# Will this change to a Trainium2 kernel pass its check?

The kernel runs 3 model parts in a row (w2v, aftf, olmo1) on the 8 cores of one Trainium2 chip. It is written with Tile and Bass and kept as a source tree under src/, which a build step joins into one file. The check builds it, runs it in the instruction-level simulator with the race detector on, and compares the outputs with a reference. The source before the change passes.

## The change

~~~diff
--- a/src/aftf/enter.py
+++ b/src/aftf/enter.py
@@ -8,7 +8,7 @@
     with section(K, "enter_aftf") as s:
         ready = norms.mean_var(s, nc, sc)
         s.dve.wait(norms.rstd(s, nc, sc, EPS, a["power"][0:64, 0:1], ready))
-        s.dve.tick(norms.normalize(nc, a["zg2"][:, :], x[:, :], sc))
+        s.pool.wait(s.dve.tick(norms.normalize(nc, a["zg2"][:, :], x[:, :], sc)))
         s.pool.tick(nc.gpsimd.tensor_tensor(out=a["xC"][:, :], in0=x[:, :], in1=a["bo2"][:, :], op=ALU.add))
         s.last(s.dve, x, a["zg2"], a["stg2"])
         s.last(s.pool, x, a["xC"], a["bo2"], a["power"])
--- a/src/aftf/plan.py
+++ b/src/aftf/plan.py
@@ -3,9 +3,9 @@
 PLAN = {
     "pos": (42 * KB, (128, 4, 512), BF16, 6, 9),
     "nearT": (156 * KB + 256, (128, 1280), BF16, 0, 10),
-    "wq2": (22 * KB, (128, 8, 128), BF16, 8, 10),
-    "wk2": (24 * KB, (128, 8, 128), BF16, 8, 10),
-    "wv2": (20 * KB, (128, 8, 128), BF16, 8, 10),
+    "wq2": (22 * KB, (128, 8, 128), BF16, 6, 10),
+    "wk2": (24 * KB, (128, 8, 128), BF16, 6, 10),
+    "wv2": (20 * KB, (128, 8, 128), BF16, 6, 10),
     "wup2": (26 * KB, (128, 8, 512), BF16, 8, 14),
     "wdn2": (34 * KB, (128, 4, 1024), BF16, 8, 14),
     "wo2": (70 * KB, (128, 8, 1024), BF16, 8, 12),
@@ -30,7 +30,7 @@
     "bo2": (199 * KB, (64, 1024), BF16, 5, 8),
     "bd2": (201 * KB, (64, 1024), BF16, 5, 15),
     "vec2": (197 * KB + 160, (128, 40), F32, 0, 15),
-    "rows2": (32 * KB + 256, (1, 4992), BF16, 1, 7),
+    "rows2": (32 * KB + 256, (1, 4992), BF16, 0, 5),
     "stg2": (197 * KB + 512, (128, 3, 16), F32, 4, 15),
     "negmax": (198 * KB + 512, (128, 8), F32, 0, 10),
     "bkrow": (198 * KB + 128, (1, 128), BF16, 0, 10),
--- a/src/olmo1/plan.py
+++ b/src/olmo1/plan.py
@@ -1,7 +1,7 @@
 from src.common.types import BF16, F32
 KB = 1024
 AT = {"gate00": 0, "gate01": 8, "up00": 46, "up01": 54, "gate10": 16, "gate11": 86, "up10": 8, "up11": 54}
-SPAN = {"gate00": (3, 15), "up00": (3, 15), "gate01": (3, 12), "up01": (3, 11), "gate10": (13, 16), "up10": (13, 16), "gate11": (13, 16), "up11": (12, 16)}
+SPAN = {"gate00": (3, 15), "up00": (3, 15), "gate01": (3, 6), "up01": (3, 6), "gate10": (13, 16), "up10": (8, 16), "gate11": (13, 16), "up11": (8, 16)}
 DOWN = {"dn00": (70, 13), "dn01": (78, 13), "dn10": (165, 16), "dn11": (26, 16)}
 PLAN = {
     **{n: (o * KB, (128, 8, 512), BF16, *SPAN[n]) for n, o in AT.items()},
--- a/src/schedule.py
+++ b/src/schedule.py
@@ -29,7 +29,7 @@
     load.entered(K)
     consts.make(K)
     qkv.zeros(K)
-    load_(K, "late_rows", load.late_rows(K))
+    load_(K, "late_rows", load.late_rows(K) + aftf_load.rows(K))
     K.read_rank()
     with exchange.round_of(K, 6, "h0_1", "mixA_d", "mixB_d", "hA_d", "pA_d0", "pA_d1"):
         w2v_enter.rows_first(K)
@@ -38,46 +38,47 @@
         rest = qkv.Rest(K, load.project(K) + load.kept(K) + load.after(K) + load.up(K))
         attend.steps(K, both, 12, rest, head=lambda s: w2v_enter.tiles(K, s))
         scatter(K, "mixA_d", "mixA_s")
-        attend.steps(K, both, 5, rest, kept=attend.FLIPS)
-        project.matmuls(K, A, aftf_load.rows(K) + olmo1_load.gate_up(K, "up00"))
+        attend.steps(K, both, 5, rest, kept=attend.FLIPS, loads=olmo1_load.gate_up(K, "up00", "up01"))
+        project.matmuls(K, A, olmo1_load.gate_up(K, "gate00", "gate01"))
         project.statistics(K, A)
+        aftf_load.columns(K)
         project.norm(K, A)
         project.columns(K, A)
         gather(K, "hA_d", "hA_s")
         project.bias(K, A)
-        attend.steps(K, both, 7, rest)
+        attend.steps(K, both, 7)
         tables.load(K, ACTF.Gelu_apprx_tanh)
-        mlp.run(K, A, range(4), loads=load.down(K) + olmo1_load.vectors(K) + aftf_load.positions(K) + olmo1_load.gate_up(K, "up01"))
-        mlp.run(K, A, downs=range(4))
+        olmo1_load.cast(K)
+        fold = olmo1_fold.Fold(K, 0)
+        olmo1_fold.steps(K, fold)
+        mlp.run(K, A, range(4), loads=load.down(K) + aftf_load.positions(K) + aftf_load.early(K) + aftf_load.after(K))
+        mlp.run(K, A, downs=range(4), dve=False)
         scatter(K, "pA_d0", "pA_s0")
-        mlp.run(K, A, downs=range(4, 8))
+        mlp.run(K, A, downs=range(4, 8), dve=False)
         pA = scatter(K, "pA_d1", "pA_s1", later=True)
         attend.steps(K, both, 4)
-        aftf_load.columns(K)
         pA()
         scatter(K, "mixB_d", "mixB_s")
     with exchange.round_of(K, 5, "x1_d", "hB_d", "mix2_d", "h2_d0", "h2_d1"):
-        finish.run(K, A, ("stg2", 0), aftf_load.early(K) + aftf_load.after(K))
+        finish.run(K, A, ("stg2", 0), olmo1_load.gate_up(K, "up11", "up10"))
         enter.run(K, a["yA"])
         project.columns(K, aftf_groups.ENTER)
         x1 = gather(K, "x1_d", "x1_s", later=True)
         project.matmuls(K, B)
         near.weigh(K)
         project.statistics(K, B)
+        near.flip(K)
         project.norm(K, B)
         project.columns(K, B)
-        near.flip(K)
-        olmo1_load.cast(K)
         x1()
         gather(K, "hB_d", "hB_s")
         project.bias(K, B)
-        warm.run(K, 5)
-        mix.run(K, aftf_load.late(K) + olmo1_load.gate_up(K, "gate00"))
+        mix.run(K, aftf_load.late(K))
         scatter(K, "mix2_d", "mix2_s")
-        fold = olmo1_fold.Fold(K, 0)
+        fold = olmo1_fold.Fold(K, 1)
         olmo1_fold.steps(K, fold, 8)
         mlp.run(K, B, (0, 1))
-        project.matmuls(K, P, aftf_load.mlp(K) + olmo1_load.gate_up(K, "gate01"))
+        project.matmuls(K, P, aftf_load.mlp(K))
         project.statistics(K, P)
         project.norm(K, P)
         mlp.run(K, B, (2,))
@@ -85,11 +86,10 @@
             project.columns(K, p)
             gather(K, p.hd, p.h)
         project.bias(K, P)
-        olmo1_fold.steps(K, fold)
         mlp.run(K, B, (3,), (0, 1), dve=False)
     with exchange.round_of(K, 7, "p2_0_d0", "p2_0_d1", "z3_d", "pB_d0", "pB_d1", "y0_root", "y1_root0"):
         stores.send_stripes(K, a["y0_root"], w2v.A.stripes, a["yA"])
-        mlp.run(K, C, range(4), range(4), loads=olmo1_load.gate_up(K, "up11", "up10", "gate10"))
+        mlp.run(K, C, range(4), range(4), loads=olmo1_load.gate_up(K, "gate10"))
         scatter(K, "p2_0_d0", "p2_0_s0")
         mlp.run(K, C, downs=range(4, 8))
         scatter(K, "p2_0_d1", "p2_0_s1")
@@ -103,7 +103,7 @@
         mlp.run(K, D, range(4))
         down.residual(K)
         tables.load(K, ACTF.Silu)
-        olmo1_fold.steps(K, olmo1_fold.Fold(K, 1))
+        olmo1_fold.steps(K, fold)
         warm.run(K, 3)
         z3()
         scatter(K, "pB_d0", "pB_s0")
--- a/src/w2v/attend.py
+++ b/src/w2v/attend.py
@@ -114,12 +114,14 @@
         step = nc.vector.tensor_scalar(out=dst, in0=src, scalar1=a["vec1"][:, BV : BV + 1], scalar2=None, op0=ALU.add)
     s.last(s.dve, mixed, a["vec1"], a.pair[2])
     return s.dve.tick(step)
-def steps(K, attend, n, rest=None, kept=FLIPS[:1], head=None):
+def steps(K, attend, n, rest=None, kept=FLIPS[:1], head=None, loads=()):
     with section(K, f"attend{attend.i}") as s:
         if head:
             head(s)
         attend.into(s)
-        for _ in range(n):
+        for i in range(n):
             attend.step(rest)
+            if i == 0:
+                K.stream.put(K, s, loads, (s.pe, s.pe.n))
     assert len(attend.copied) == len(attend.flipped) or attend.flipped[-1][1] in kept, "the transposes of a paused unit would be lost"
 
--- a/src/w2v/plan.py
+++ b/src/w2v/plan.py
@@ -3,7 +3,7 @@
 PLAN = {
     **{f"xt{t}": ((46 + 2 * t) * KB, (128, 1024), BF16, 0, 0) for t in range(5)},
     "xe1": (56 * KB, (80, 1024), BF16, 0, 0),
-    "sq": (33 * KB, (128, 4, 1024), BF16, 0, 0),
+    "sq": (147 * KB + 512, (128, 4, 1024), BF16, 0, 0),
     "h0_s": (58 * KB, (128, 8, 80), BF16, 0, 1),
     "h0_0": (0, (128, 8, 640), BF16, 0, 2),
     "h0_1": (10 * KB, (128, 8, 640), BF16, 0, 2),
--- a/src/w2v/qkv.py
+++ b/src/w2v/qkv.py
@@ -38,8 +38,8 @@
 def parity(cols, odd):
     return cols.rearrange("p (i two) -> p i two", two=2)[:, :, odd]
 class Rest:
-    CHUNKS = {2: (1, 1), 3: (1, 1), 4: (1, 1), 5: (2, 1), 6: (1, 1), 7: (1, 0), 12: (3, 0), 13: (0, 1), 14: (0, 1), 15: (0, 1)}
-    WARM = {0: 3, 1: 7, 7: 1, 9: 2, 10: 3, 13: 2, 14: 2, 15: 2, 16: 3, **{i: 3 for i in range(17, 24)}}
+    CHUNKS = {2: (2, 1), 3: (2, 1), 4: (2, 1), 5: (2, 1), 12: (3, 0), 13: (0, 1), 14: (0, 1), 15: (0, 1)}
+    WARM = {0: 3, 1: 7, 6: 2, 7: 2, 9: 2, 10: 3, 13: 2, 14: 2, 15: 2, 16: 5}
     NEEDS = (5, 11, 12)
     def __init__(self, K, loads):
         self.K, self.h0, self.h1, self.marks, self.loads = K, K.A["h0_0"], K.A["h0_1"], [], loads
@@ -53,7 +53,7 @@
         if not place and i in self.NEEDS:
             s.pe.wait(*self.marks)
         if place == 2 and i in self.WARM:
-            bank = 7 if 7 < i < 12 or i > 16 else 5
+            bank = 7 if 5 < i < 12 else 5
             s.pe.wait(*self.free[bank])
             warm.matmuls(K, K.A.bank(bank), self.WARM[i])
             s.last(s.pe, K.A["ident"], K.A.pair[bank // 2])
~~~

## Review

The diff moves loads and folds in the schedule, and spans of tiles in the plans. What does the unchanged src/schedule.py call around the hunks?

~~~text
$ cat -n src/schedule.py | sed -n '1,80p'
1	from src.aftf import enter, mix, near
2	from src.aftf import groups as aftf_groups
3	from src.aftf import load as aftf_load
4	from src.aftf import plan as aftf_plan
5	from src.common import arena, consts, exchange, finish, mlp, project, stores, tables, warm
6	from src.common.context import Kernel
7	from src.common.types import ACTF
8	from src.olmo1 import down, gateup
9	from src.olmo1 import enter as olmo1_enter
10	from src.olmo1 import fold as olmo1_fold
11	from src.olmo1 import load as olmo1_load
12	from src.olmo1 import plan as olmo1_plan
13	from src.w2v import attend, load, qkv
14	from src.w2v import enter as w2v_enter
15	from src.w2v import config as w2v
16	from src.w2v import plan as w2v_plan
17	from src.w2v.groups import GROUP
18	PLAN = {**consts.PLAN, **w2v_plan.PLAN, **aftf_plan.PLAN, **olmo1_plan.PLAN}
19	def run(tc, ins, outs):
20	    nc = tc.nc
21	    with nc.sbuf_tensor("arena", [128, arena.SIZE // 4], arena.F32) as slab:
22	        K = Kernel(tc, ins, outs, arena.Arena(nc, slab, PLAN))
23	        with tc.manual_schedule():
24	            stages(K)
25	def stages(K):
26	    a, load_ = K.A, K.stream.issue
27	    A, B, (C, D), P = GROUP["A"], GROUP["B"], aftf_groups.STRIPES, aftf_groups.PROJECT
28	    load_(K, "first", load.first(K))
29	    load.entered(K)
30	    consts.make(K)
31	    qkv.zeros(K)
32	    load_(K, "late_rows", load.late_rows(K))
33	    K.read_rank()
34	    with exchange.round_of(K, 6, "h0_1", "mixA_d", "mixB_d", "hA_d", "pA_d0", "pA_d1"):
35	        w2v_enter.rows_first(K)
36	        gather(K, "h0_1", "h0_s")
37	        both = attend.Attend(K, (w2v.A, w2v.B))
38	        rest = qkv.Rest(K, load.project(K) + load.kept(K) + load.after(K) + load.up(K))
39	        attend.steps(K, both, 12, rest, head=lambda s: w2v_enter.tiles(K, s))
40	        scatter(K, "mixA_d", "mixA_s")
41	        attend.steps(K, both, 5, rest, kept=attend.FLIPS)
42	        project.matmuls(K, A, aftf_load.rows(K) + olmo1_load.gate_up(K, "up00"))
43	        project.statistics(K, A)
44	        project.norm(K, A)
45	        project.columns(K, A)
46	        gather(K, "hA_d", "hA_s")
47	        project.bias(K, A)
48	        attend.steps(K, both, 7, rest)
49	        tables.load(K, ACTF.Gelu_apprx_tanh)
50	        mlp.run(K, A, range(4), loads=load.down(K) + olmo1_load.vectors(K) + aftf_load.positions(K) + olmo1_load.gate_up(K, "up01"))
51	        mlp.run(K, A, downs=range(4))
52	        scatter(K, "pA_d0", "pA_s0")
53	        mlp.run(K, A, downs=range(4, 8))
54	        pA = scatter(K, "pA_d1", "pA_s1", later=True)
55	        attend.steps(K, both, 4)
56	        aftf_load.columns(K)
57	        pA()
58	        scatter(K, "mixB_d", "mixB_s")
59	    with exchange.round_of(K, 5, "x1_d", "hB_d", "mix2_d", "h2_d0", "h2_d1"):
60	        finish.run(K, A, ("stg2", 0), aftf_load.early(K) + aftf_load.after(K))
61	        enter.run(K, a["yA"])
62	        project.columns(K, aftf_groups.ENTER)
63	        x1 = gather(K, "x1_d", "x1_s", later=True)
64	        project.matmuls(K, B)
65	        near.weigh(K)
66	        project.statistics(K, B)
67	        project.norm(K, B)
68	        project.columns(K, B)
69	        near.flip(K)
70	        olmo1_load.cast(K)
71	        x1()
72	        gather(K, "hB_d", "hB_s")
73	        project.bias(K, B)
74	        warm.run(K, 5)
75	        mix.run(K, aftf_load.late(K) + olmo1_load.gate_up(K, "gate00"))
76	        scatter(K, "mix2_d", "mix2_s")
77	        fold = olmo1_fold.Fold(K, 0)
78	        olmo1_fold.steps(K, fold, 8)
79	        mlp.run(K, B, (0, 1))
80	        project.matmuls(K, P, aftf_load.mlp(K) + olmo1_load.gate_up(K, "gate01"))
~~~

Line 50 of src/schedule.py loads olmo1_load.vectors(K), which the diff drops, and the new schedule calls olmo1_load.cast(K) earlier. Where are vectors, cast, rows and columns defined and called over src/, and which tiles do those lines name?

~~~text
$ grep -rnE 'vectors|def (cast|rows|columns|early|after|late|positions|late_rows|gate_up|entered|first)\b|_load\.|vec3|rows2|vec2|vecb' src
src/olmo1/plan.py:25:    "vec3": (197 * KB + 320, (128, 16), F32, 0, 15),
src/olmo1/plan.py:26:    "vec3_b": (197 * KB + 384, (128, 16), BF16, 0, 5),
src/olmo1/fold.py:17:        high, g, t = a[f"{w}{self.c}1"], a["vec3"], a[f"ft{self.c}{self.i % 3}"]
src/olmo1/fold.py:23:        low, g, t = a[f"{w}{self.c}0"], a["vec3"], a[f"ft{self.c}{(self.i - 1) % 3}"]
src/olmo1/enter.py:13:def columns(K):
src/olmo1/load.py:1:def vectors(K):
src/olmo1/load.py:2:    t = K.A["vec3_b"]
src/olmo1/load.py:4:def cast(K):
src/olmo1/load.py:5:    K.nc.gpsimd.tensor_copy(K.A["vec3"][:, :], K.A["vec3_b"][:, :])
src/olmo1/load.py:6:def gate_up(K, *names):
src/schedule.py:42:        project.matmuls(K, A, aftf_load.rows(K) + olmo1_load.gate_up(K, "up00"))
src/schedule.py:50:        mlp.run(K, A, range(4), loads=load.down(K) + olmo1_load.vectors(K) + aftf_load.positions(K) + olmo1_load.gate_up(K, "up01"))
src/schedule.py:56:        aftf_load.columns(K)
src/schedule.py:60:        finish.run(K, A, ("stg2", 0), aftf_load.early(K) + aftf_load.after(K))
src/schedule.py:70:        olmo1_load.cast(K)
src/schedule.py:75:        mix.run(K, aftf_load.late(K) + olmo1_load.gate_up(K, "gate00"))
src/schedule.py:80:        project.matmuls(K, P, aftf_load.mlp(K) + olmo1_load.gate_up(K, "gate01"))
src/schedule.py:92:        mlp.run(K, C, range(4), range(4), loads=olmo1_load.gate_up(K, "up11", "up10", "gate10"))
src/schedule.py:97:        finish.run(K, C, ("stg2", 2), olmo1_load.gate_up(K, "gate11") + olmo1_load.down(K, "dn00"))
src/schedule.py:113:            gateup.quarter(K, q, () if q else olmo1_load.down(K, "dn01", "dn10", "dn11"))
src/common/project.py:42:def columns(K, p):
src/aftf/mix.py:30:    vec, m = a["vec2"], a["negmax"]
src/aftf/groups.py:3:ENTER = SimpleNamespace(T=MINE, at=0, z="zg2", h="x1_s", vec="vec2", gain=GA, bias=BA, banks=(4, 5))
src/aftf/groups.py:7:        T=32, at=32 * h, z="zg2", h=f"h2_s{h}", vec="vec2", gain=GM, bias=BM, banks=((4, 5), (0, 2))[h], hd=f"h2_d{h}", wup="wup2", hid=f"hid2_{h}", bup=BUP,
src/aftf/near.py:3:def columns(r):
src/aftf/plan.py:32:    "vec2": (197 * KB + 160, (128, 40), F32, 0, 15),
src/aftf/plan.py:33:    "rows2": (32 * KB + 256, (1, 4992), BF16, 1, 7),
src/aftf/load.py:2:from src.common import vectors
src/aftf/load.py:7:def rows(K):
src/aftf/load.py:8:    return [vectors.row(K, "rows2", "aftf_" + n, c) for n, c in ROW.items()]
src/aftf/load.py:9:def columns(K):
src/aftf/load.py:11:    with section(K, "vectors_aftf") as s:
src/aftf/load.py:13:        s.dve.wait(s.pe.tick(vectors.flip(K, ps, a["rows2"], COLUMNS)))
src/aftf/load.py:14:        nc.vector.tensor_copy(a["bkrow"][:, :], a["rows2"][:, c : c + 128])
src/aftf/load.py:15:        s.dve.tick(nc.vector.tensor_copy(a["vec2"][:, 0:39], ps))
src/aftf/load.py:16:        s.last(s.pe, a["rows2"], a["ones"])
src/aftf/load.py:17:        s.last(s.dve, a["rows2"], a["bkrow"], a["vec2"], a.pair[2])
src/aftf/load.py:18:def after(K):
src/aftf/load.py:20:def positions(K):
src/aftf/load.py:22:def early(K):
(52 lines in all)
~~~

The grep showed vectors and cast at src/olmo1/load.py lines 1 and 4, with vec3_b read by cast at line 5; the list was cut at 40 of 52 lines, so other writers are not excluded. What does line 3 do, and what guards the read in cast?

~~~text
$ cat -n src/olmo1/load.py | sed -n '1,30p'
1	def vectors(K):
2	    t = K.A["vec3_b"]
3	    return [(t, t[:, :].rearrange("p (h k) -> p h k", h=2), K.ins["olmo1_g_m"][:].rearrange("(h p k) -> p h k", h=2, k=8))]
4	def cast(K):
5	    K.nc.gpsimd.tensor_copy(K.A["vec3"][:, :], K.A["vec3_b"][:, :])
6	def gate_up(K, *names):
7	    loads = []
8	    for n in names:
9	        c, h, src = int(n[-2]), int(n[-1]), K.ins["olmo1_w_" + n[:-2]]
10	        rows = src[1024 * h : 1024 * h + 1024, 512 * c : 512 * c + 512]
11	        loads.append((K.A[n], K.A[n][:, :, :], rows.rearrange("(p k) n -> p k n", k=8)))
12	    return loads
13	def down(K, *names):
14	    loads = []
15	    for n in names:
16	        c, j = int(n[-2]), int(n[-1])
17	        rows = K.ins["olmo1_w_down"][512 * c : 512 * c + 512, :].rearrange("(p j) n -> p j n", j=4)
18	        for half in (slice(0, 1024), slice(1024, 2048)):
19	            loads.append((K.A[n], K.A[n][:, :, half], rows[:, 2 * j : 2 * j + 2, half]))
20	    return loads
~~~

Which lines over src/ name vec3 or vec3_b or call a vectors function, and so could write vec3_b after the diff drops the call in line 50 of src/schedule.py?

~~~text
$ grep -rnE 'vec3|vectors\(|"_b"|_b"|_b\b|olmo1_load|olmo1 import load|\.cast\(' src
src/olmo1/plan.py:25:    "vec3": (197 * KB + 320, (128, 16), F32, 0, 15),
src/olmo1/plan.py:26:    "vec3_b": (197 * KB + 384, (128, 16), BF16, 0, 5),
src/olmo1/fold.py:17:        high, g, t = a[f"{w}{self.c}1"], a["vec3"], a[f"ft{self.c}{self.i % 3}"]
src/olmo1/fold.py:23:        low, g, t = a[f"{w}{self.c}0"], a["vec3"], a[f"ft{self.c}{(self.i - 1) % 3}"]
src/olmo1/load.py:1:def vectors(K):
src/olmo1/load.py:2:    t = K.A["vec3_b"]
src/olmo1/load.py:5:    K.nc.gpsimd.tensor_copy(K.A["vec3"][:, :], K.A["vec3_b"][:, :])
src/schedule.py:11:from src.olmo1 import load as olmo1_load
src/schedule.py:42:        project.matmuls(K, A, aftf_load.rows(K) + olmo1_load.gate_up(K, "up00"))
src/schedule.py:50:        mlp.run(K, A, range(4), loads=load.down(K) + olmo1_load.vectors(K) + aftf_load.positions(K) + olmo1_load.gate_up(K, "up01"))
src/schedule.py:70:        olmo1_load.cast(K)
src/schedule.py:75:        mix.run(K, aftf_load.late(K) + olmo1_load.gate_up(K, "gate00"))
src/schedule.py:80:        project.matmuls(K, P, aftf_load.mlp(K) + olmo1_load.gate_up(K, "gate01"))
src/schedule.py:92:        mlp.run(K, C, range(4), range(4), loads=olmo1_load.gate_up(K, "up11", "up10", "gate10"))
src/schedule.py:97:        finish.run(K, C, ("stg2", 2), olmo1_load.gate_up(K, "gate11") + olmo1_load.down(K, "dn00"))
src/schedule.py:113:            gateup.quarter(K, q, () if q else olmo1_load.down(K, "dn01", "dn10", "dn11"))
src/shards.py:1:ALL = ("core_a", "core_b", "hbm")
~~~

Both lists agree: load.py line 5 reads vec3_b, line 3 is what fills it, and the name-based grep shows no other writer, while the diff keeps cast and drops vectors. How does the arena in src/common give out a tile, and does it check overlap, release or unwritten reads?

~~~text
$ grep -rnE . src/common/arena.py
1:from src.common.types import BF16, F32
2:SIZE = 207 * 1024
3:PAIRS = 4
4:ROOT = {"y0_root": [1280, 1024], "y1_root0": [256, 1024], "y1_root1": [256, 1024], "y2_root0": [256, 1536], "y2_root1": [256, 512]}
5:def width(shape, dtype):
6:    n = 4 if dtype == F32 else 2
7:    for d in shape[1:]:
8:        n *= d
9:    return n
10:def check(plan):
11:    rows = [(o, o + width(s, t), a, b, n) for n, (o, s, t, a, b) in plan.items()]
12:    for i, (lo, hi, a, b, n) in enumerate(rows):
13:        assert hi <= SIZE and lo % 32 == 0, f"{n} ends at {hi}"
14:        for lo2, hi2, a2, b2, n2 in rows[:i]:
15:            assert hi <= lo2 or hi2 <= lo or b < a2 or b2 < a, f"{n} and {n2} share bytes in stages {max(a, a2)}..{min(b, b2)}"
16:class Arena:
17:    def __init__(self, nc, slab, plan):
18:        check(plan)
19:        base = nc.lookup_mloc(slab).addr
20:        self.t = {n: nc.alloc_sbuf_tensor_at(n, list(s), t, offset=base + o) for n, (o, s, t, _, _) in plan.items()}
21:        for name, shape in ROOT.items():
22:            self.t[name] = nc.dram_tensor(name, shape, BF16)
23:        self.pair = [nc.alloc_psum_tensor(f"pair{i}", [128, 2, 512], F32) for i in range(PAIRS)]
24:    def __getitem__(self, name):
25:        return self.t[name]
26:    def bank(self, i):
27:        return self.pair[i // 2][:, i % 2, :]
28:    def half(self, i):
29:        return self.pair[i // 2][:, i % 2, :].bitcast(BF16)
~~~

The offsets and stages in each plan decide whether memory overlaps once wq2, rows2, sq, gate01, up01, up10 and up11 move. Which offsets, sizes and spans does src/aftf/plan.py give to its planned tiles?

~~~text
$ grep -rnE 'KB.*(BF16|F32|I32|U8|U32)' src/aftf/plan.py
4:    "pos": (42 * KB, (128, 4, 512), BF16, 6, 9),
5:    "nearT": (156 * KB + 256, (128, 1280), BF16, 0, 10),
6:    "wq2": (22 * KB, (128, 8, 128), BF16, 8, 10),
7:    "wk2": (24 * KB, (128, 8, 128), BF16, 8, 10),
8:    "wv2": (20 * KB, (128, 8, 128), BF16, 8, 10),
9:    "wup2": (26 * KB, (128, 8, 512), BF16, 8, 14),
10:    "wdn2": (34 * KB, (128, 4, 1024), BF16, 8, 14),
11:    "wo2": (70 * KB, (128, 8, 1024), BF16, 8, 12),
12:    "x1_s": (123 * KB + 512, (128, 8, 64), BF16, 8, 10),
13:    "x1_d": (135 * KB, (128, 8, 512), BF16, 7, 10),
14:    "heT": (62 * KB, (128, 512), BF16, 10, 10),
15:    "hvT": (63 * KB, (128, 512), BF16, 10, 10),
16:    "sig": (64 * KB, (128, 512), BF16, 10, 10),
17:    "heN": (65 * KB, (128, 4, 128), BF16, 10, 10),
18:    "hvN": (66 * KB, (128, 4, 128), BF16, 10, 10),
19:    "rden": (114 * KB, (128, 512), F32, 10, 10),
20:    "mix2_s": (119 * KB, (128, 8, 64), BF16, 10, 12),
21:    "mix2_d": (120 * KB, (128, 8, 64), BF16, 10, 12),
22:    "xC": (110 * KB, (64, 1024), F32, 8, 15),
23:    "zg2": (205 * KB, (64, 1024), BF16, 8, 15),
24:    **{f"h2_s{h}": (124 * KB + 512 + 512 * h, (128, 8, 32), BF16, 12, 14) for h in range(2)},
25:    **{f"h2_d{h}": ((127 + 4 * h) * KB, (128, 8, 256), BF16, 10, 14) for h in range(2)},
26:    **{f"hid2_{h}": ((155 + 2 * h) * KB, (128, 4, 256), BF16, 14, 14) for h in range(2)},
27:    **{f"p2_{h}_s{j}": ((165 + 8 * h + 2 * j) * KB, (128, 8, 128), BF16, 14, 15) for h in range(2) for j in range(2)},
28:    **{f"p2_{h}_d{j}": ((169 + 8 * h + 2 * j) * KB, (128, 8, 128), BF16, 10, 15) for h in range(2) for j in range(2)},
29:    "y2": (42 * KB, (64, 1024), BF16, 15, 17),
30:    "bo2": (199 * KB, (64, 1024), BF16, 5, 8),
31:    "bd2": (201 * KB, (64, 1024), BF16, 5, 15),
32:    "vec2": (197 * KB + 160, (128, 40), F32, 0, 15),
33:    "rows2": (32 * KB + 256, (1, 4992), BF16, 1, 7),
34:    "stg2": (197 * KB + 512, (128, 3, 16), F32, 4, 15),
35:    "negmax": (198 * KB + 512, (128, 8), F32, 0, 10),
36:    "bkrow": (198 * KB + 128, (1, 128), BF16, 0, 10),
~~~

The move of loads depends on the queue. Where does src/common make the stream object?

~~~text
$ cat -n src/common/context.py | sed -n '1,60p'
1	from dataclasses import dataclass, field
2	from typing import Any
3	from src.common.section import ENGINES
4	from src.common.stream import Stream
5	@dataclass
6	class Kernel:
7	    tc: Any
8	    ins: dict
9	    outs: list
10	    A: Any
11	    sems: list = field(default_factory=list)
12	    stream: Any = None
13	    round: Any = None
14	    rank: Any = None
15	    def __post_init__(self):
16	        self.stream = Stream(self.tc)
17	        self.sems = [self.tc.alloc_semaphore("steps_" + e) for e in ENGINES]
18	    def read_rank(self):
19	        self.rank = self.nc.sync.partition_id()
20	    @property
21	    def nc(self):
22	        return self.tc.nc
~~~

The check function at src/common/arena.py line 15 asserts on shared bytes in shared stages, and lines 16 to 25 place memory without tracking readers; Kernel lines 15 to 17 make the Stream and allocate the steps_ semaphores, and the waits of the Stream are not shown. Which w2v tiles share bytes with rows2, now spanning 0 to 5, sq at 147.5 KB, and wq2, wk2, wv2 from stage 6?

~~~text
$ cat -n src/w2v/plan.py | sed -n '1,60p'
1	from src.common.types import BF16, F32
2	KB = 1024
3	PLAN = {
4	    **{f"xt{t}": ((46 + 2 * t) * KB, (128, 1024), BF16, 0, 0) for t in range(5)},
5	    "xe1": (56 * KB, (80, 1024), BF16, 0, 0),
6	    "sq": (33 * KB, (128, 4, 1024), BF16, 0, 0),
7	    "h0_s": (58 * KB, (128, 8, 80), BF16, 0, 1),
8	    "h0_0": (0, (128, 8, 640), BF16, 0, 2),
9	    "h0_1": (10 * KB, (128, 8, 640), BF16, 0, 2),
10	    "wq1": (121 * KB, (128, 8, 128), BF16, 0, 2),
11	    "wk1": (123 * KB, (128, 8, 128), BF16, 0, 2),
12	    "wv1": (125 * KB, (128, 8, 128), BF16, 0, 2),
13	    "vT": (190 * KB, (128, 640), BF16, 1, 2),
14	    "qA": (135 * KB, (128, 512), BF16, 0, 6),
15	    "qB": (136 * KB, (128, 768), BF16, 0, 6),
16	    "kT0": (137 * KB + 512, (128, 1280), BF16, 0, 5),
17	    "kT1": (159 * KB, (128, 1280), BF16, 0, 5),
18	    "v": (140 * KB, (128, 10, 128), BF16, 0, 6),
19	    "p0": (142 * KB + 512, (128, 640), BF16, 2, 6),
20	    "p1": (142 * KB + 1792, (128, 640), BF16, 2, 6),
21	    "p2": (142 * KB + 3072, (128, 640), BF16, 2, 6),
22	    "p3": (142 * KB + 4352, (128, 640), BF16, 2, 6),
23	    **{f"pT{i}": ((181 * KB, 147 * KB + 512)[i // 2] + 4480 * (i % 2), (128, 5, 448), BF16, 2, 6) for i in range(4)},
24	    "wo1": (70 * KB, (128, 8, 1024), BF16, 0, 7),
25	    "wup1": (86 * KB, (128, 8, 512), BF16, 0, 9),
26	    "wdn1": (94 * KB, (128, 4, 1024), BF16, 0, 11),
27	    "xA": (102 * KB, (64, 1024), F32, 0, 8),
28	    "xB": (106 * KB, (96, 1024), F32, 0, 13),
29	    "xAb": (110 * KB, (64, 1024), BF16, 0, 5),
30	    "xBb": (195 * KB, (96, 1024), BF16, 0, 9),
31	    "mixA_s": (114 * KB, (128, 8, 64), BF16, 2, 4),
32	    "mixA_d": (115 * KB, (128, 8, 64), BF16, 0, 4),
33	    "mixB_s": (116 * KB, (128, 8, 96), BF16, 3, 7),
34	    "mixB_d": (117 * KB + 512, (128, 8, 96), BF16, 0, 7),
35	    "hA_s": (121 * KB, (128, 8, 64), BF16, 4, 6),
36	    "hB_s": (122 * KB, (128, 8, 96), BF16, 7, 9),
37	    "hA_d": (127 * KB, (128, 8, 512), BF16, 0, 6),
38	    "hB_d": (143 * KB, (128, 8, 768), BF16, 7, 9),
39	    "hidA": (159 * KB, (128, 4, 512), BF16, 6, 6),
40	    "hidB": (159 * KB, (128, 4, 768), BF16, 9, 11),
41	    **{f"pA_s{h}": (165 * KB + 4096 * h, (128, 8, 256), BF16, 6, 8) for h in range(2)},
42	    **{f"pA_d{h}": (173 * KB + 4096 * h, (128, 8, 256), BF16, 0, 8) for h in range(2)},
43	    **{f"pB_s{h}": (181 * KB + 6144 * h, (128, 8, 384), BF16, 11, 13) for h in range(2)},
44	    **{f"pB_d{h}": (143 * KB + 6144 * h, (128, 8, 384), BF16, 11, 13) for h in range(2)},
45	    "yA": (193 * KB, (64, 1024), BF16, 8, 10),
46	    "yB": (195 * KB, (96, 1024), BF16, 13, 14),
47	    "rows0": (22 * KB, (1, 2304), BF16, 0, 0),
48	    "rows1": (27 * KB, (1, 2688), BF16, 0, 1),
49	    "vec0": (198 * KB + 576, (128, 18), F32, 0, 2),
50	    "vec1": (197 * KB, (128, 40), F32, 0, 13),
51	    "bo1": (66 * KB, (1, 1024), BF16, 0, 7),
52	    "bd1": (68 * KB, (96, 1024), BF16, 0, 13),
53	    "st1": (62 * KB + 512, (128, 6, 16), F32, 0, 1),
54	    "stg1": (197 * KB + 768, (128, 2, 16), F32, 4, 13),
55	    "att1": (63 * KB, (128, 24, 4), F32, 2, 6),
56	    "zg": (64 * KB, (96, 1024), BF16, 4, 7),
57	}
~~~

The olmo1 spans move too: gate01 and up01 to 3 to 6, up10 and up11 to 8 to 16. What lies at their bytes in src/olmo1/plan.py, including the fold tiles that a fold before stage 6 would touch?

~~~text
$ cat -n src/olmo1/plan.py | sed -n '1,40p'
1	from src.common.types import BF16, F32
2	KB = 1024
3	AT = {"gate00": 0, "gate01": 8, "up00": 46, "up01": 54, "gate10": 16, "gate11": 86, "up10": 8, "up11": 54}
4	SPAN = {"gate00": (3, 15), "up00": (3, 15), "gate01": (3, 12), "up01": (3, 11), "gate10": (13, 16), "up10": (13, 16), "gate11": (13, 16), "up11": (12, 16)}
5	DOWN = {"dn00": (70, 13), "dn01": (78, 13), "dn10": (165, 16), "dn11": (26, 16)}
6	PLAN = {
7	    **{n: (o * KB, (128, 8, 512), BF16, *SPAN[n]) for n, o in AT.items()},
8	    **{n: (o * KB, (128, 2, 2048), BF16, since, 17) for n, (o, since) in DOWN.items()},
9	    **{f"ft0{i}": ((16 + i) * KB, (128, 512), BF16, 6, 12) for i in range(3)},
10	    **{f"ft1{i}": ((102 + i) * KB, (128, 512), BF16, 9, 16) for i in range(3)},
11	    "z3_s": (67 * KB, (128, 8, 32), BF16, 15, 16),
12	    "z3_d": (135 * KB, (128, 8, 256), BF16, 11, 16),
13	    **{f"hid3_s{q}": ((62 + q) * KB, (128, 2, 256), BF16, 16, 17) for q in range(4)},
14	    "sg0": (193 * KB, (128, 256), F32, 16, 16),
15	    "sg1": (194 * KB, (128, 256), F32, 16, 16),
16	    "y1T": (66 * KB, (128, 256), BF16, 15, 17),
17	    "p3_s0": (102 * KB, (128, 8, 384), BF16, 17, 17),
18	    "p3_s1": (114 * KB, (128, 8, 128), BF16, 17, 17),
19	    "p3_d0": (127 * KB, (128, 8, 384), BF16, 16, 17),
20	    "p3_d1": (133 * KB, (128, 8, 128), BF16, 16, 17),
21	    "y3T0": (67 * KB, (128, 384), BF16, 17, 17),
22	    "y3T1": (66 * KB + 512, (128, 128), BF16, 17, 17),
23	    "y3_0": (121 * KB, (32, 1536), BF16, 17, 17),
24	    "y3_1": (124 * KB, (32, 512), BF16, 17, 17),
25	    "vec3": (197 * KB + 320, (128, 16), F32, 0, 15),
26	    "vec3_b": (197 * KB + 384, (128, 16), BF16, 0, 5),
27	}
~~~

Folds name vec3 at src/olmo1/fold.py lines 17 and 23, by the first grep. On which engine does the fold use vec3, which cast fills on gpsimd with no wait or tick in lines 4 and 5 of src/olmo1/load.py?

~~~text
$ cat -n src/olmo1/fold.py | sed -n '1,50p'
1	from src.common.section import section
2	from src.common.types import ALU
3	class Fold:
4	    def __init__(self, K, c):
5	        self.K, self.c, self.i, self.scaled, self.added = K, c, 0, [], []
6	        self.todo = [(w, k) for w in ("up", "gate") for k in range(8)]
7	    def into(self, s):
8	        self.s = s
9	    def step(self):
10	        if self.i < len(self.todo):
11	            self.scaled.append(self.scale(*self.todo[self.i]))
12	        if 0 < self.i <= len(self.todo):
13	            self.add(*self.todo[self.i - 1])
14	        self.i += 1
15	    def scale(self, w, k):
16	        s, a, nc = self.s, self.K.A, self.K.nc
17	        high, g, t = a[f"{w}{self.c}1"], a["vec3"], a[f"ft{self.c}{self.i % 3}"]
18	        s.last(s.dve, high, g, t)
19	        s.dve.wait(*self.added[-2:-1])
20	        return s.dve.tick(nc.vector.tensor_scalar(out=t[:, :], in0=high[:, k, :], scalar1=g[:, 8 + k : 9 + k], scalar2=None, op0=ALU.mult))
21	    def add(self, w, k):
22	        s, a, nc = self.s, self.K.A, self.K.nc
23	        low, g, t = a[f"{w}{self.c}0"], a["vec3"], a[f"ft{self.c}{(self.i - 1) % 3}"]
24	        s.dve.wait(self.scaled[self.i - 1])
25	        s.last(s.dve, low, g, t)
26	        w_, gain = low[:, k, :], g[:, k : k + 1]
27	        step = nc.vector.scalar_tensor_tensor(out=w_, in0=w_, scalar=gain, in1=t[:, :], op0=ALU.mult, op1=ALU.add)
28	        self.added.append(s.dve.tick(step))
29	def steps(K, fold, n=None):
30	    left = len(fold.todo) + 1 - fold.i
31	    n = left if n is None else min(n, left)
32	    if not n:
33	        return
34	    with section(K, f"fold{fold.c}{fold.i}") as s:
35	        fold.into(s)
36	        for _ in range(n):
37	            fold.step()
~~~

The moved loads go through stream.put and stream.issue. What in src/common/stream.py decides when a load may overwrite its bytes, and do later readers obtain any wait from it?

~~~text
$ cat -n src/common/stream.py | sed -n '1,60p'
1	from src.common.section import section, whole
2	RING = 8
3	class Stream:
4	    def __init__(self, tc):
5	        self.ring = [tc.alloc_semaphore(f"load{i}") for i in range(RING)]
6	        self.turn = 0
7	    def put(self, K, s, loads, *marks):
8	        s.sp.wait(*marks)
9	        for tensor, dst, src, *slow in loads:
10	            sem = self.ring[self.turn % RING]
11	            n = s.loads.get(sem.num, 0)
12	            if self.turn >= RING:
13	                K.nc.sync.wait_ge(sem, n)
14	            s.loads[sem.num] = n + 16
15	            K.nc.sync.dma_start(out=dst, in_=src, allow_slow_non_contiguous=bool(slow)).then_inc(sem, 16)
16	            s.done.setdefault((sem, n + 16), []).append(whole(tensor))
17	            self.turn += 1
18	    def issue(self, K, name, loads):
19	        with section(K, "load_" + name) as s:
20	            self.put(K, s, loads)
21	def folded(K, name, src, k=8):
22	    t = K.A[name]
23	    return t, whole(t), K.ins[src][:, :].rearrange("(p k) n -> p k n", k=k)
24	def blocked(K, name, src):
25	    t = K.A[name]
26	    return t, whole(t), K.ins[src][:, :].rearrange("(k p) n -> p k n", p=128)
~~~

fold.py lines 17 to 28 multiply weights by vec3 on s.dve; stream.py lines 15 and 16 mark only tensors in loads, and the read plan lines show no shared bytes at the new spans. After the diff no load fills vec3_b: does lib/ treat a read of unwritten SBUF as a build error or as a simulator error?

~~~text
$ grep -rnE '[Uu]ninit|unwritten|never written|before (it is |being )?written|read before|not been written' lib/concourse
(library or docs, not printed)
~~~

bass_interp_rust.pyi lines 453 to 465 answer the question for the simulator: its uninitialized-read check is on by default and raises for unwritten bytes or another tensor's. Those lines did not show a build error of that kind. What does the check of the changed kernel report for the read of vec3_b in olmo1_load.cast?

## Verdict

1. The change brings cast and the first fold forward, moves loads and spans, and removes olmo1_load.vectors(K) from the loads at src/schedule.py line 50 without adding it elsewhere.
2. Before: src/olmo1/load.py line 3 filled vec3_b from olmo1_g_m; cast at schedule line 70 copied it on gpsimd (load.py line 5).
3. vec3_b (197 KB + 384) is therefore unwritten when cast reads it.
4. The simulator stub, bass_interp_rust.pyi lines 453 to 465, says that the uninitialized-read check is on by default and raises. Fold scales by vec3 (src/olmo1/fold.py lines 20 and 27) only after that.
5. Memory: rows2 ends at 32 KB + 256 + 9984 bytes = 42 KB, where pos begins. gate01 and up01 end at stage 6, before up10 and up11 begin at 8. sq ends at 155.5 KB, below nearT at 156.25 KB; pT2 and pT3 begin at stage 2. The plans read show no clash; the plan of consts was not read.
6. Open: the new waits in enter.py, the counts of CHUNKS and WARM with bank 7, the stream marks in attend.steps, and the order of cast with the fold. Nothing read shows them failing, and they weigh less than the missing load.

Forecast: bad read.

## The check

~~~text
tile_stack_w2v_aftf_olmo1.py: 39 modules, 1454 lines
E   concourse.bass_interp.WorkerFailure: Worker process crashed during simulation: 1 (exit code 1), 4 (exit code 1), 5 (exit code 1), 6 (exit code 1), 7 (exit code 1), 8 (exit code 1)
E   Worker 1 raised RuntimeError: Attempt to read data for sbuf tensor timed_kernel/vec3_b_241 (id: 154) accessed memory that's uninitialized [len(self.mem_ids) = 154]
E   caused by RuntimeError: in instruction I-1394: OpDebugInfo(OpDebugInfoData { op_name: None, tensorizer_id: None, filename: Some("tile_stack_w2v_aftf_olmo1.py"), lineno: Some(814), bass_funcname: Some("olmo1_load__cast"), kernel_name: Some("test_tile_stack_w2v_aftf_olmo1:timed_kernel"), 
E   (The other workers' errors are in this exception's `raised`, and on stderr.)
1 failed
~~~

## Finding the cause

The check names vec3_b as uninitialized in olmo1_load__cast, so the missing load is confirmed. Before a new place is chosen for the load: how does src/common/section.py turn s.loads, s.done and s.last into an order that a later call such as cast, outside a section, can rely on?

~~~text
$ grep -rnE . src/common/section.py
1:from contextlib import contextmanager
2:ENGINES = ("tensor", "scalar", "vector", "gpsimd")
3:def whole(t):
4:    return t[tuple(slice(None) for _ in t.shape)]
5:class Clock:
6:    def __init__(self, section, engine, sem):
7:        self.section, self.engine, self.sem, self.n, self.seen = section, engine, sem, 0, {}
8:    def tick(self, step):
9:        step.then_inc(self.sem, 1)
10:        self.n += 1
11:        return self, self.n
12:    def wait(self, *marks):
13:        for clock, n in marks:
14:            if clock.section is self.section and self.seen.get(clock, 0) < n:
15:                self.seen[clock] = n
16:                self.engine.wait_ge(clock.sem, n)
17:class Section:
18:    def __init__(self, nc, sems, done):
19:        self.done, self.at_end, self.loads = done, {}, {}
20:        self.sp = Clock(self, nc.sync, None)
21:        self.clocks = [Clock(self, getattr(nc, e), sem) for e, sem in zip(ENGINES, sems)]
22:        self.pe, self.act, self.dve, self.pool = self.clocks
23:    def free(self, mark, *tensors):
24:        self.done.setdefault((mark[0].sem, mark[1]), []).extend(map(whole, tensors))
25:    def last(self, clock, *tensors):
26:        for t in tensors:
27:            self.at_end[clock, t.name] = t
28:    def close(self):
29:        for (clock, _), t in self.at_end.items():
30:            self.free((clock, clock.n), t)
31:        for c in self.clocks:
32:            if c.n:
33:                self.done.setdefault((c.sem, c.n), [])
34:@contextmanager
35:def section(K, name):
36:    done = {}
37:    with K.nc.named_scope(name), K.tc.tile_critical(name=name, done=done):
38:        s = Section(K.nc, K.sems, done)
39:        yield s
40:        s.close()
~~~

In the changed schedule, project.matmuls for group A takes loads before the moved cast. How does project.matmuls in src/common/project.py issue its loads, and on which marks do they wait?

~~~text
$ cat -n src/common/project.py | sed -n '1,50p'
1	from src.common import norms
2	from src.common.section import section
3	from src.common.types import ACTF, ALU
4	def matmuls(K, p, loads=()):
5	    nc, a, T = K.nc, K.A, p.T
6	    mix, w = a[p.mix], a[p.w]
7	    with section(K, "project_" + p.x) as s:
8	        for half, bank in enumerate(p.halves):
9	            ps, cols = a.bank(bank)[0:T, :], slice(512 * half, 512 * half + 512)
10	            if p.bias_row:
11	                nc.tensor.matmul(ps, lhsT=a["ones"][0:1, 0:T], rhs=a[p.bias_row][0:1, cols], start=True, stop=False)
12	                s.last(s.pe, a["ones"], a[p.bias_row])
13	            for r in range(8):
14	                mm = nc.tensor.matmul(ps, lhsT=mix[:, r, :], rhs=w[:, r, cols], start=r == 0 and not p.bias_row, stop=r == 7)
15	                if half == r == 0:
16	                    K.stream.put(K, s, loads, s.pe.tick(mm))
17	            s.free(s.pe.tick(mm), a.pair[bank // 2])
18	        s.last(s.pe, mix, w)
19	def statistics(K, p):
20	    nc, a, T = K.nc, K.A, p.T
21	    x, xb, sc = a[p.x], a[p.xb], a[p.scratch][0:T, p.row, :]
22	    with section(K, "stats_" + p.x) as s:
23	        for half, bank in enumerate(p.halves):
24	            ps, cols = a.bank(bank), slice(512 * half, 512 * half + 512)
25	            s.dve.wait(s.dve.tick(nc.vector.tensor_tensor(out=x[:, cols], in0=xb[:, cols], in1=ps[0:T, :], op=ALU.add)))
26	            s.last(s.dve, a.pair[bank // 2])
27	            ready = s.dve.tick(nc.vector.bn_stats(out=sc[:, 2 + 6 * half : 8 + 6 * half], in_=x[:, cols]))
28	        norms.rstd(s, nc, sc, p.eps, a["power"][0:T, 0:1], norms.mean_var(s, nc, sc, ready))
29	        s.last(s.dve, x, xb)
30	        s.last(s.pool, a["power"], a[p.scratch])
31	def norm(K, p):
32	    nc, a, T = K.nc, K.A, p.T
33	    x, z, sc = a[p.x], a[p.z], a[p.scratch][0:T, p.row, :]
34	    with section(K, "norm_" + p.x) as s:
35	        s.dve.tick(norms.normalize(nc, z[0:T, :], x[:, :], sc))
36	        s.last(s.dve, x, z, a[p.scratch])
37	def bias(K, p):
38	    x, after = K.A[p.x], K.A[p.after]
39	    with section(K, "bias_" + p.x) as s:
40	        s.pool.tick(K.nc.gpsimd.tensor_tensor(out=x[:, :], in0=x[:, :], in1=after[0 : p.T, :], op=ALU.add))
41	        s.last(s.pool, x, after)
42	def columns(K, p):
43	    nc, a, T = K.nc, K.A, p.T
44	    z, h, vec = a[p.z], a[p.h], a[p.vec]
45	    with section(K, "columns_" + p.h) as s:
46	        for half, clock in enumerate((s.dve, s.act)):
47	            ps, chunks = a.half(p.banks[half]), (range(5), range(5, 8))[half]
48	            for i, k in enumerate(chunks):
49	                x = z[p.at : p.at + T, :].rearrange("p (f k) -> p f k", k=8)[:, :, k]
50	                step = nc.tensor.transpose(ps[:, T * i : T * i + T], x, a["ident"][p.at : p.at + T, p.at : p.at + T])
~~~

The changed schedule decides where vec3_b can be loaded before cast. Which calls now stand between late_rows and the moved cast, and which loads do they take?

~~~text
$ cat -n src/schedule.py | sed -n '28,65p'
28	    load_(K, "first", load.first(K))
29	    load.entered(K)
30	    consts.make(K)
31	    qkv.zeros(K)
32	    load_(K, "late_rows", load.late_rows(K) + aftf_load.rows(K))
33	    K.read_rank()
34	    with exchange.round_of(K, 6, "h0_1", "mixA_d", "mixB_d", "hA_d", "pA_d0", "pA_d1"):
35	        w2v_enter.rows_first(K)
36	        gather(K, "h0_1", "h0_s")
37	        both = attend.Attend(K, (w2v.A, w2v.B))
38	        rest = qkv.Rest(K, load.project(K) + load.kept(K) + load.after(K) + load.up(K))
39	        attend.steps(K, both, 12, rest, head=lambda s: w2v_enter.tiles(K, s))
40	        scatter(K, "mixA_d", "mixA_s")
41	        attend.steps(K, both, 5, rest, kept=attend.FLIPS, loads=olmo1_load.gate_up(K, "up00", "up01"))
42	        project.matmuls(K, A, olmo1_load.gate_up(K, "gate00", "gate01"))
43	        project.statistics(K, A)
44	        aftf_load.columns(K)
45	        project.norm(K, A)
46	        project.columns(K, A)
47	        gather(K, "hA_d", "hA_s")
48	        project.bias(K, A)
49	        attend.steps(K, both, 7)
50	        tables.load(K, ACTF.Gelu_apprx_tanh)
51	        olmo1_load.cast(K)
52	        fold = olmo1_fold.Fold(K, 0)
53	        olmo1_fold.steps(K, fold)
54	        mlp.run(K, A, range(4), loads=load.down(K) + aftf_load.positions(K) + aftf_load.early(K) + aftf_load.after(K))
55	        mlp.run(K, A, downs=range(4), dve=False)
56	        scatter(K, "pA_d0", "pA_s0")
57	        mlp.run(K, A, downs=range(4, 8), dve=False)
58	        pA = scatter(K, "pA_d1", "pA_s1", later=True)
59	        attend.steps(K, both, 4)
60	        pA()
61	        scatter(K, "mixB_d", "mixB_s")
62	    with exchange.round_of(K, 5, "x1_d", "hB_d", "mix2_d", "h2_d0", "h2_d1"):
63	        finish.run(K, A, ("stg2", 0), olmo1_load.gate_up(K, "up11", "up10"))
64	        enter.run(K, a["yA"])
65	        project.columns(K, aftf_groups.ENTER)
~~~

Stream.put enters each load's tensor under its semaphore and count in the done map that section gives to tc.tile_critical; lines 42 and 51 of src/schedule.py leave room for a load before cast. Does the check pass when project.matmuls for A loads vec3_b first?

The message names vec3_b, uninitialized, read in olmo1_load__cast. The gpsimd copy at src/olmo1/load.py line 5 reads vec3_b, and the load list built by vectors, lines 1 to 3, is what fills it. The change took olmo1_load.vectors(K) out of the loads of mlp.run for A (line 50 of the old src/schedule.py) and moved cast ahead of that mlp.run, to line 51 of the new one, but put the vectors load nowhere else. So cast copies bytes that no load has written. The load has to be issued before line 51. The project.matmuls call at line 42 precedes it and already passes loads to K.stream.put; vec3_b, 32 bytes a partition at 197 KB + 384, is planned for stages 0 to 5.

~~~diff
--- a/src/schedule.py
+++ b/src/schedule.py
@@ -39,7 +39,7 @@
         attend.steps(K, both, 12, rest, head=lambda s: w2v_enter.tiles(K, s))
         scatter(K, "mixA_d", "mixA_s")
         attend.steps(K, both, 5, rest, kept=attend.FLIPS, loads=olmo1_load.gate_up(K, "up00", "up01"))
-        project.matmuls(K, A, olmo1_load.gate_up(K, "gate00", "gate01"))
+        project.matmuls(K, A, olmo1_load.vectors(K) + olmo1_load.gate_up(K, "gate00", "gate01"))
         project.statistics(K, A)
         aftf_load.columns(K)
         project.norm(K, A)
~~~

The uninitialized read of vec3_b should vanish, because its load is issued in the project.matmuls section, before cast in the program. The check likely passes; the waits in enter.py, the CHUNKS and WARM tables and the early fold were not traced in full, so a second fault there remains possible.

~~~text
tile_stack_w2v_aftf_olmo1.py: 39 modules, 1454 lines
Relative error of output 0 in the simulator: 3.680e-03
Relative error of output 1 in the simulator: 4.888e-03
Relative error of output 2 in the simulator: 5.939e-03
1 passed
~~~

## Why

The change dropped olmo1_load.vectors(K) from the loads of mlp.run for A in src/schedule.py, yet kept olmo1_load.cast(K) and moved it ahead of that mlp.run. The load that vectors returns fills vec3_b from olmo1_g_m (src/olmo1/load.py line 3), and cast copies vec3_b into vec3 on gpsimd (line 5). The run of the changed kernel stopped with an uninitialized read of vec3_b in olmo1_load__cast. With olmo1_load.vectors(K) added to the loads of project.matmuls for A, ahead of cast, and nothing else edited, the check passed, which bears out the missing load as the cause.

To carry away: in the source before the change and in the version that passed, a call ahead of olmo1_load.cast(K) loads vec3_b, while the version that failed kept cast without that load.

Read before the verdict: src/schedule.py:1-80, src/olmo1/load.py:1-30, src/common/context.py:1-60, src/w2v/plan.py:1-60, src/olmo1/plan.py:1-40, src/olmo1/fold.py:1-50, src/common/stream.py:1-60.
